# Will this change to a Trainium2 kernel pass its check?

The kernel runs 3 model parts in a row (gptneo, difft, gpt2xl) on the 8 cores of one Trainium2 chip. It is written with Tile and Bass and kept as a source tree under src/, which a build step joins into one file. The check builds it, runs it in the instruction-level simulator with the race detector on, and compares the outputs with a reference. The source before the change passes.

## The change

~~~diff
--- /dev/null
+++ b/src/common/rownorm.py
@@ -0,0 +1,14 @@
+from src.common.ctx import ACT
+def stats(k, x, bn, mv, ln, rs, v, a):
+    dve, act, w = k.dve, k.act, x.shape[1] // 4
+    for j in range(4):
+        last = dve.bn_stats(out=bn[:, j, :], in_=x[:, j * w : j * w + w])
+    last.then_inc(v[0], 1)
+    dve.wait_ge(v[0], v[1] + 1)
+    dve.wait_ge(*a)
+    dve.bn_aggr(out=mv, in_=bn[:]).then_inc(v[0], 1)
+    act.wait_ge(v[0], v[1] + 2)
+    act.activation(out=ln, in_=mv[:, 1:2], func=ACT.Ln, bias=k.m.eps[:, 0:1]).then_inc(a[0], 1)
+    act.wait_ge(a[0], a[1] + 1)
+    act.activation(out=rs, in_=ln, func=ACT.Exp, scale=-0.5).then_inc(a[0], 1)
+
--- /dev/null
+++ b/src/common/softmax.py
@@ -0,0 +1,16 @@
+from src.common.ctx import ACT, ALU, AX
+def exps(k, pe, v, x, out, scale, mx, nm, rs, free):
+    dve, act, w = k.dve, k.act, out[0].shape[1]
+    for h in range(len(out)):
+        dve.wait_ge(pe[0], pe[1] + 1 + h)
+        dve.reduce_max(out=mx[:, h : h + 1], in_=k.bank[4 + h][:, :w], axis=AX.X).then_inc(v[0], 1)
+    dve.wait_ge(v[0], v[1] + len(out))
+    dve.tensor_scalar(out=nm, in0=mx, scalar1=-scale, scalar2=None, op0=ALU.mult).then_inc(v[0], 1)
+    act.wait_ge(v[0], v[1] + len(out) + 1)
+    for pair in free:
+        act.wait_ge(*pair)
+    for h, p in enumerate(out):
+        act.activation(
+            out=p, in_=k.bank[4 + h][:, :w], func=ACT.Exp, scale=scale, bias=nm[:, h : h + 1], accum_out=rs[:, h : h + 1]
+        ).then_inc(x, 1)
+
--- a/src/difft/attn.py
+++ b/src/difft/attn.py
@@ -1,4 +1,5 @@
-from src.common.ctx import ACT, ALU, AX, BF16, G
+from src.common import softmax
+from src.common.ctx import ACT, ALU, BF16, G
 from src.difft.config import E, GROUP_OF, H, SCALE, V
 from src.difft.plan import double, single
 SMALL = {"mx": (0, 2), "nm": (2, 4), "rs": (4, 6), "ri": (6, 8), "co": (8, 10), "ss": (10, 11), "ln": (11, 12), "rstd": (12, 13)}
@@ -6,7 +7,7 @@
     t = double(k, "d_st", i)
     return lambda name: t[:, SMALL[name][0] : SMALL[name][1]]
 def scores(k, at, n, i):
-    m, s, pe, act, dve = k.m, k.s, k.pe, k.act, k.dve
+    m, s, pe = k.m, k.s, k.pe
     w = (i + 1) * 128
     p, st, q, q0 = double(k, "d_p", i), stats(k, i), single(k, "d_q", i), i * 128 if i else 0
     pe.wait_ge(s.rt_v, 4 * (GROUP_OF[i] + 1))
@@ -15,18 +16,9 @@
         out = k.bank[4 + hh]
         pe.matmul(out[:, :w], q[:, hh, q0 : q0 + 128], m.d_k[:, hh, :w], start=True, stop=False)
         pe.matmul(out[:, w - 128 : w], m.identb[:], m.maskd[:], start=False, stop=True).then_inc(s.ds_pe, 1)
-    for hh in range(H):
-        dve.wait_ge(s.ds_pe, 2 * i + 1 + hh)
-        dve.reduce_max(out=st("mx")[:, hh : hh + 1], in_=k.bank[4 + hh][:, :w], axis=AX.X).then_inc(s.ds_v, 1)
-    dve.wait_ge(s.ds_v, 3 * i + 2)
-    dve.tensor_scalar(out=st("nm"), in0=st("mx"), scalar1=-SCALE, scalar2=None, op0=ALU.mult).then_inc(s.ds_v, 1)
-    act.wait_ge(s.ds_v, 3 * i + 3)
-    if i >= 2:
-        act.wait_ge(s.dw_pe, i - 1)
-    for hh in range(H):
-        act.activation(
-            out=p[:, hh, :w], in_=k.bank[4 + hh][:, :w], func=ACT.Exp, scale=SCALE, bias=st("nm")[:, hh : hh + 1], accum_out=st("rs")[:, hh : hh + 1]
-        ).then_inc(s.ds_x, 1)
+    free = [(s.dw_pe, i - 1)] if i >= 2 else []
+    out = [p[:, hh, :w] for hh in range(H)]
+    softmax.exps(k, (s.ds_pe, 2 * i), (s.ds_v, 3 * i), s.ds_x, out, SCALE, st("mx"), st("nm"), st("rs"), free)
 def weights(k, at, n, i):
     m, s, dve = k.m, k.s, k.dve
     w = (i + 1) * 128
--- a/src/gpt2xl/enter.py
+++ b/src/gpt2xl/enter.py
@@ -1,6 +1,6 @@
-from src.common import exchange, own, rows
+from src.common import exchange, own, rownorm, rows
 from src.common.chunks import chunk
-from src.common.ctx import ACT, ALU, G
+from src.common.ctx import ALU, G
 from src.gpt2xl.config import A, B, B_A, B_O, C, D, G_A, P
 from src.order import E
 def send(k, at, n):
@@ -10,25 +10,16 @@
     k.pool.remote_dma_broadcast_einops(m.x3[:, :1536], m.xo[:], s.ag_x, s.txx, repeat="R p f -> S (R p) f")
     return n
 def norm(k, at, n, load):
-    m, s, dve, act = k.m, k.s, k.dve, k.act
+    m, s, dve = k.m, k.s, k.dve
     for pad in (m.x3[:, D:], m.x3n[:, D:], m.x_recv[:, D:], m.qd[:]):
         last = dve.memset(pad, 0.0)
     last.then_inc(s.q_v, 1)
     dve.wait_ge(s.ag_x, exchange.SENDERS)
     dve.tensor_copy(out=m.x3[:, 1536:D], in_=m.x3[:, :64]).then_inc(s.in_v, 1)
-    for j in range(4):
-        if j == 3:
-            dve.wait_ge(s.in_v, 1)
-        last = dve.bn_stats(out=m.x_bn[:, j, :], in_=m.x3[:, j * 400 : j * 400 + 400])
-    last.then_inc(s.in_v, 1)
-    dve.wait_ge(s.in_v, 2)
-    dve.bn_aggr(out=m.x_mv[:], in_=m.x_bn[:]).then_inc(s.in_v, 1)
+    dve.wait_ge(s.in_v, 1)
     if load:
-        act.preload_act_table_set(own.TABLE)
-    act.wait_ge(s.in_v, 3)
-    act.activation(out=m.x_ln[:], in_=m.x_mv[:, 1:2], func=ACT.Ln, bias=m.eps[:, 0:1]).then_inc(s.in_a, 1)
-    act.wait_ge(s.in_a, 1)
-    act.activation(out=m.x_rs[:], in_=m.x_ln[:], func=ACT.Exp, scale=-0.5).then_inc(s.in_a, 1)
+        own.fetch(k, at, n)
+    rownorm.stats(k, m.x3[:, :D], m.x_bn, m.x_mv[:], m.x_ln[:], m.x_rs[:], (s.in_v, 1), (s.in_a, 0))
     dve.wait_ge(s.in_a, 2)
     dve.tensor_scalar(
         out=m.x3n[:, :D], in0=m.x3[:, :D], scalar1=m.x_mv[:, 0:1], scalar2=m.x_rs[:, 0:1], op0=ALU.subtract, op1=ALU.mult
--- a/src/gptneo/attn.py
+++ b/src/gptneo/attn.py
@@ -1,11 +1,12 @@
-from src.common.ctx import ACT, ALU, AX, BF16, G
+from src.common import softmax
+from src.common.ctx import ACT, ALU, BF16, G
 from src.gptneo.config import E, H, SCALE
 def span(t):
     first = max(0, t - 2)
     return first, t - first + 1
 def scores(k, at, n, t):
     nq = at["qk", t]
-    m, s, pe, act, dve = k.m, k.s, k.pe, k.act, k.dve
+    m, s, pe = k.m, k.s, k.pe
     q = (m.q0, m.q1)[t % 2]
     first, nk = span(t)
     w = nk * 128
@@ -17,17 +18,8 @@
         if nk == 3:
             pe.matmul(out[:, :128], m.identb[:], m.maskf[:], start=False, stop=False)
         pe.matmul(out[:, w - 128 : w], m.identb[:], m.maskd[:], start=False, stop=True).then_inc(s.at_pe, 1)
-    for hh in range(H):
-        dve.wait_ge(s.at_pe, 3 * t + 1 + hh)
-        dve.reduce_max(out=m.mx[:, hh : hh + 1], in_=k.bank[4 + hh][:, :w], axis=AX.X).then_inc(s.at_v, 1)
-    dve.wait_ge(s.at_v, 7 * t + 2)
-    dve.wait_ge(s.at_x, 2 * t)
-    dve.tensor_scalar(out=m.nm[:], in0=m.mx[:], scalar1=-SCALE, scalar2=None, op0=ALU.mult).then_inc(s.at_v, 1)
-    act.wait_ge(s.at_v, 7 * t + 3)
-    for hh in range(H):
-        act.activation(
-            out=m.p[:, hh, :w], in_=k.bank[4 + hh][:, :w], func=ACT.Exp, scale=SCALE, bias=m.nm[:, hh : hh + 1], accum_out=m.rs[:, hh : hh + 1]
-        ).then_inc(s.at_x, 1)
+    out = [m.p[:, hh, :w] for hh in range(H)]
+    softmax.exps(k, (s.at_pe, 3 * t), (s.at_v, 7 * t), s.at_x, out, SCALE, m.mx[:], m.nm[:], m.rs[:], [])
 def weights(k, at, n, t):
     m, s, pe, dve = k.m, k.s, k.pe, k.dve
     nk = span(t)[1]
--- a/src/gptneo/norm_in.py
+++ b/src/gptneo/norm_in.py
@@ -1,22 +1,14 @@
+from src.common import rownorm
 from src.common.ctx import ACT, ALU, BF16, G
 from src.common.stream import landed
 from src.gptneo.config import B_A, C, G_A
 from src.loads import J
 def stats(k, at, n, t):
-    m, s, act, dve = k.m, k.s, k.act, k.dve
-    x = (m.xin0, m.xin1)[t % 2]
+    m, s, dve = k.m, k.s, k.dve
     landed(dve, k, J[f"x{t}"])
     dve.wait_ge(s.ln_v, 3 * t)
-    for j in range(4):
-        last = dve.bn_stats(out=m.bn[:, j, :], in_=x[:, j * 512 : j * 512 + 512])
-    last.then_inc(s.ln_v, 1)
-    dve.wait_ge(s.ln_v, 3 * t + 1)
-    dve.wait_ge(s.ln_a, 2 * t)
-    dve.bn_aggr(out=m.mv[:], in_=m.bn[:]).then_inc(s.ln_v, 1)
-    act.wait_ge(s.ln_v, 3 * t + 2)
-    act.activation(out=m.lnv[:], in_=m.mv[:, 1:2], func=ACT.Ln, bias=m.eps[:, 0:1]).then_inc(s.ln_a, 1)
-    act.wait_ge(s.ln_a, 2 * t + 1)
-    act.activation(out=m.rstd[:], in_=m.lnv[:], func=ACT.Exp, scale=-0.5).then_inc(s.ln_a, 1)
+    x = (m.xin0, m.xin1)[t % 2][:]
+    rownorm.stats(k, x, m.bn, m.mv[:], m.lnv[:], m.rstd[:], (s.ln_v, 3 * t), (s.ln_a, 2 * t))
 def scale(k, at, n, t):
     m, s, dve = k.m, k.s, k.dve
     x = (m.xin0, m.xin1)[t % 2]
~~~

## Review

The change drops the wait of dve on s.at_x at 2 * t in src/gptneo/attn.py and replaces a preload in src/gpt2xl/enter.py with own.fetch. What do the remaining parts of src/gptneo/attn.py write, read and wait for around m.nm, m.p and m.rs?

~~~text
$ cat -n src/gptneo/attn.py | sed -n '1,80p'
1	from src.common.ctx import ACT, ALU, AX, BF16, G
2	from src.gptneo.config import E, H, SCALE
3	def span(t):
4	    first = max(0, t - 2)
5	    return first, t - first + 1
6	def scores(k, at, n, t):
7	    nq = at["qk", t]
8	    m, s, pe, act, dve = k.m, k.s, k.pe, k.act, k.dve
9	    q = (m.q0, m.q1)[t % 2]
10	    first, nk = span(t)
11	    w = nk * 128
12	    pe.wait_ge(s.gfree[nq % G], nq // G + 1)
13	    pe.wait_ge(s.at_x, 2 * t)
14	    for hh in range(H):
15	        out = k.bank[4 + hh]
16	        pe.matmul(out[:, :w], q[:, hh, :], m.kT[:, hh, first * 128 : first * 128 + w], start=True, stop=False)
17	        if nk == 3:
18	            pe.matmul(out[:, :128], m.identb[:], m.maskf[:], start=False, stop=False)
19	        pe.matmul(out[:, w - 128 : w], m.identb[:], m.maskd[:], start=False, stop=True).then_inc(s.at_pe, 1)
20	    for hh in range(H):
21	        dve.wait_ge(s.at_pe, 3 * t + 1 + hh)
22	        dve.reduce_max(out=m.mx[:, hh : hh + 1], in_=k.bank[4 + hh][:, :w], axis=AX.X).then_inc(s.at_v, 1)
23	    dve.wait_ge(s.at_v, 7 * t + 2)
24	    dve.wait_ge(s.at_x, 2 * t)
25	    dve.tensor_scalar(out=m.nm[:], in0=m.mx[:], scalar1=-SCALE, scalar2=None, op0=ALU.mult).then_inc(s.at_v, 1)
26	    act.wait_ge(s.at_v, 7 * t + 3)
27	    for hh in range(H):
28	        act.activation(
29	            out=m.p[:, hh, :w], in_=k.bank[4 + hh][:, :w], func=ACT.Exp, scale=SCALE, bias=m.nm[:, hh : hh + 1], accum_out=m.rs[:, hh : hh + 1]
30	        ).then_inc(s.at_x, 1)
31	def weights(k, at, n, t):
32	    m, s, pe, dve = k.m, k.s, k.pe, k.dve
33	    nk = span(t)[1]
34	    dve.wait_ge(s.at_x, 2 * t + 2)
35	    dve.reciprocal(out=m.ri[:], in_=m.rs[:]).then_inc(s.at_v, 1)
36	    dve.wait_ge(s.at_v, 7 * t + 4)
37	    for hh in range(H):
38	        p = m.p[:, hh, : nk * 128]
39	        dve.tensor_scalar(out=p, in0=p, scalar1=m.ri[:, hh : hh + 1], scalar2=None, op0=ALU.mult).then_inc(s.at_v, 1)
40	    pe.wait_ge(s.at_v, 7 * t + 6)
41	    pT = k.bank[6][:].bitcast(BF16)
42	    for hh in range(H):
43	        for j in range(nk):
44	            col = (hh * 3 + j) * 128
45	            last = pe.transpose(pT[:, col : col + 128], m.p[:, hh, j * 128 : j * 128 + 128], m.identb[:])
46	    last.then_inc(s.at_pe, 1)
47	    dve.wait_ge(s.at_pe, 3 * t + 3)
48	    if t:
49	        mix_1 = at["mix", t - 1]
50	        dve.wait_ge(s.gfull[mix_1 % G], mix_1 // G + 1)
51	    dve.tensor_copy(
52	        out=m.pT[:, :, :nk, :], in_=pT[:, : H * 384].rearrange("p (h j q) -> p h j q", h=H, j=3)[:, :, :nk, :]
53	    ).then_inc(s.at_v, 1)
54	def mix(k, at, n, t):
55	    at["mix", t] = n
56	    nv = at["v", t]
57	    m, s, pe, act = k.m, k.s, k.pe, k.act
58	    out = (m.mix0, m.mix1)[t % 2]
59	    first, nk = span(t)
60	    b = n % G
61	    pe.wait_ge(s.at_v, 7 * t + 7)
62	    pe.wait_ge(s.gfree[nv % G], nv // G + 1)
63	    pe.wait_ge(s.gfree[b], n // G)
64	    for hh in range(H):
65	        for j in range(nk):
66	            last = pe.matmul(
67	                k.bank[b][:, hh * 128 : hh * 128 + 128], m.v[:, first + j, hh * E : hh * E + E], m.pT[:, hh, j, :], start=j == 0, stop=j == nk - 1
68	            )
69	    last.then_inc(s.gfull[b], 1)
70	    act.wait_ge(s.gfull[b], n // G + 1)
71	    if t >= 2:
72	        no_2 = at["o", t - 2]
73	        act.wait_ge(s.gfull[no_2 % G], no_2 // G + 1)
74	    act.activation(out=out[:].rearrange("p h e -> p (h e)"), in_=k.bank[b][:, : H * 128], func=ACT.Copy).then_inc(s.gfree[b], 1)
75	    return n + 1
~~~

The lines show m.nm, m.p and m.rs with one copy each, and PE line 13 waits on s.at_x at 2 * t before it fills the banks that dve reads. Which lines define and use own.fetch, own.TABLE, preload_act_table_set and in_v or in_a anywhere in src/?

~~~text
$ grep -rnE 'own\.|def fetch|TABLE|preload_act|in_v\b|in_a\b' src
src/gptneo/exchange.py:19:    ps = own.fold(k, e, (getattr(s, f"a2a_o{g}"), exchange.SENDERS), [m.recv[:, t, :] for t in GROUPS[g]], m.sel16, D, C, A)
src/gptneo/exchange.py:20:    own.add(k, e, x, ps, x)
src/gptneo/exchange.py:21:    own.sums(k, e, q, x, 128, C, mean=True)
src/gptneo/exchange.py:24:    own.centred(k, e, q, x, 128, C, D)
src/gptneo/exchange.py:25:    own.gained(k, e, q, x, 128, C, k.m.vc1[:, G_M : G_M + C], True)
src/gptneo/exchange.py:31:    own.rstd(k, e, q, w, 128, D, True, load)
src/gptneo/exchange.py:32:    h, sent = own.buffer(k, q)
src/gptneo/exchange.py:33:    own.apply(k, e, q, h[:, : C * w].rearrange("p (c t) -> p c t", c=C), 128, C, m.vc1[:, B_M : B_M + C])
src/gptneo/exchange.py:36:    k.pool.wait_ge(s.ex_v, own.DVE * (e + 1))
src/gptneo/out.py:9:    ps = own.fold(k, e, (getattr(s, f"a2a_d{x}"), exchange.SENDERS), [m.recv[:, t, :] for t in tiles], m.sel16, D, C, A, alone)
src/gptneo/out.py:11:    own.add(k, e, m.y0T[:, :, tok], ps, m.res[:, :, tok], alone)
src/schedule.py:45:    k.act.preload_act_table_set(own.TABLE)
src/schedule.py:83:        k, at, n, (own.fetch,), (dprep.cut,), *(down(0, u) for u in range(4)), (dprep.tables,), *(down(1, u) for u in range(5)),
src/schedule.py:100:        (dqkv.turn, 2, kk), (dattn.mix, 2), up(0, 0), (dattn.out, 2), (doproj.tile, 2), up(0, 1), (own.fetch,), (dattn.scores, 3),
src/schedule.py:101:        (dattn.weights, 3), up(0, 2), (dattn.turn, 3), up(0, 3), down(0, 0), (dex.attn_fold, 1), (own.fetch,), (dattn.mix, 3), down(0, 1),
src/schedule.py:107:        (xenter.own_rows,), (load, xplan.value_load, ("xq",)), *((xkeys.turn, u) for u in range(6, 12)), (own.fetch,), (xattn.scores,),
src/schedule.py:111:        k, at, n, down(1, 0), down(1, 1), down(1, 2), (xblocks.oproj,), (own.fetch,), *(down(1, u) for u in range(3, 6)), (xex.attn_out,),
src/common/consts.py:66:    k.dve.tensor_copy(out=k.m.selown[:], in_=k.m.x_core[:, : k.m.selown.shape[1]]).then_inc(k.s.cst_v, 1)
src/common/own.py:4:TABLE = "natural_log_exp_and_others"
src/common/own.py:5:def fetch(k, at, n):
src/common/own.py:6:    k.act.preload_act_table_set(TABLE)
src/common/sems.py:11:    "in_v", "in_a", "q_v", "xa_pe", "xa_v", "xa_a", "f_v", "f_a", "f_r",
src/difft/exchange.py:17:    own.gained(k, E[name], Q[name], x, 128, C, k.m.vc2[:, gain : gain + C])
src/difft/exchange.py:18:    own.sums(k, E[name], Q[name], x, 128, C, mean=False)
src/difft/exchange.py:21:    own.rstd(k, e, q, w, 128, D, False, load)
src/difft/exchange.py:22:    h, sent = own.buffer(k, q)
src/difft/exchange.py:23:    own.scaled(k, e, q, h[:, : C * w].rearrange("p (c t) -> p c t", c=C), 128, C)
src/difft/exchange.py:24:    k.pool.wait_ge(k.s.ex_v, own.DVE * (e + 1))
src/difft/exchange.py:35:    ps = own.fold(k, e, (getattr(s, f"a2a_p{g}"), exchange.SENDERS), recv(k, g), m.sel16, D, C, A)
src/difft/exchange.py:36:    own.add(k, e, x, ps, m.y0T[:, :C, tok])
src/difft/exchange.py:44:    ps = own.fold(k, e, (getattr(s, f"a2a_e{g}"), exchange.SENDERS), recv(k, g), m.sel16, D, C, A, alone=True)
src/difft/exchange.py:45:    own.add(k, e, m.y1T[:, :, t0:t1], ps, m.res[:, :C, tokens(g)], alone=True)
src/gpt2xl/enter.py:8:    n = rows.turn(k, n, m.y1T[:, :, :16], 1536, (s.ex_v, own.DVE * (E["e0"] + 1)), m.xo)
src/gpt2xl/enter.py:18:    dve.tensor_copy(out=m.x3[:, 1536:D], in_=m.x3[:, :64]).then_inc(s.in_v, 1)
src/gpt2xl/enter.py:21:            dve.wait_ge(s.in_v, 1)
src/gpt2xl/enter.py:23:    last.then_inc(s.in_v, 1)
src/gpt2xl/enter.py:24:    dve.wait_ge(s.in_v, 2)
src/gpt2xl/enter.py:25:    dve.bn_aggr(out=m.x_mv[:], in_=m.x_bn[:]).then_inc(s.in_v, 1)
src/gpt2xl/enter.py:27:        act.preload_act_table_set(own.TABLE)
src/gpt2xl/enter.py:28:    act.wait_ge(s.in_v, 3)
(62 lines in all)
~~~

own.fetch in src/common/own.py line 6 makes the same preload as line 27 of src/gpt2xl/enter.py. The change adds src/common/rownorm.py and src/common/softmax.py beside existing modules, and src/build.py joins the tree. How does the joining treat imports, module names and equal function names?

~~~text
$ cat -n src/build.py | sed -n '1,70p'
1	"""Joins the modules under src/ into the graded kernel file: python src/build.py [output file].
2	
3	The modules import each other as usual, by full path: "from src.common.arena import place", "from src.common import arena".
4	The walk starts at src/main.py. In the joined file each module's top-level names get the module's path as a prefix, so two
5	modules may use the same name. Not supported: "import *", imports of src modules inside a function, look-ups of a
6	module's names by string (globals(), getattr on a module), assignments to another module's names.
7	"""
8	import ast
9	import json
10	import sys
11	from pathlib import Path
12	
13	SRC = Path(__file__).resolve().parent
14	NAME = (SRC / "NAME").read_text().strip()
15	FUNCS = (ast.FunctionDef, ast.AsyncFunctionDef, ast.Lambda)
16	COMPS = (ast.ListComp, ast.SetComp, ast.DictComp, ast.GeneratorExp)
17	
18	
19	def path_of(module):
20	    return SRC.parent / (module.replace(".", "/") + ".py")
21	
22	
23	def bound(nodes):
24	    """Names that these statements bind in their own scope."""
25	    out, todo = set(), list(nodes)
26	    while todo:
27	        n = todo.pop()
28	        if isinstance(n, (ast.FunctionDef, ast.AsyncFunctionDef, ast.ClassDef)):
29	            out.add(n.name)
30	        elif isinstance(n, (ast.Import, ast.ImportFrom)):
31	            out |= {(a.asname or a.name).split(".")[0] for a in n.names}
32	        elif isinstance(n, COMPS):
33	            todo += [x for x in ast.walk(n) if isinstance(x, ast.NamedExpr)]
34	        elif not isinstance(n, ast.Lambda):
35	            if isinstance(n, ast.Name) and not isinstance(n.ctx, ast.Load):
36	                out.add(n.id)
37	            if isinstance(n, (ast.ExceptHandler, ast.MatchAs, ast.MatchStar)) and n.name:
38	                out.add(n.name)
39	            todo += ast.iter_child_nodes(n)
40	    return out
41	
42	
43	class Module:
44	    def __init__(self, name):
45	        self.name, self.text = name, path_of(name).read_text()
46	        self.tree = ast.parse(self.text, str(path_of(name)))
47	        self.prefix = "" if name == "src.main" else name.removeprefix("src.").replace(".", "_") + "__"
48	        self.names, self.modules, self.drop, self.edits, self.strong, self.futures = {}, {}, [], [], set(), []
49	        for n in ast.walk(self.tree):
50	            ours = isinstance(n, ast.ImportFrom) and (n.level or (n.module or "").split(".")[0] == "src")
51	            ours = ours or isinstance(n, ast.Import) and any(a.name.split(".")[0] == "src" for a in n.names)
52	            if ours and (n not in self.tree.body or getattr(n, "level", 0)):
53	                sys.exit(f"{path_of(name)}:{n.lineno}: import src modules at the top of the file, by full path")
54	            if ours:
55	                self.drop.append(n)
56	                for a in n.names:
57	                    if isinstance(n, ast.Import):
58	                        if not a.asname:
59	                            sys.exit(f"{path_of(name)}:{n.lineno}: write 'import {a.name} as x'")
60	                        self.modules[a.asname] = a.name
61	                    elif path_of(f"{n.module}.{a.name}").exists():
62	                        self.modules[a.asname or a.name] = f"{n.module}.{a.name}"
63	                    else:
64	                        self.names[a.asname or a.name] = (n.module, a.name, n.lineno)
65	            elif isinstance(n, ast.ImportFrom) and n.module == "__future__":
66	                self.drop.append(n)
67	        self.own = bound(n for n in self.tree.body if n not in self.drop)
68	        self.imports = list(dict.fromkeys([m for m, _, _ in self.names.values()] + list(self.modules.values())))
69	
70	    def resolve(self, name, at):
~~~

src/build.py gives the names of each module except src.main a path prefix, and its first half separates modules from names. Which order of rows, stages and turns does src/schedule.py give to the gptneo functions that the change touches?

~~~text
$ cat -n src/schedule.py | sed -n '1,80p'
1	from src import layout, sections
2	from src.common import consts, own, rows, stream
3	from src.common.ctx import G
4	from src.difft import attn as dattn
5	from src.difft import exchange as dex
6	from src.difft import ffn as dffn
7	from src.difft import oproj as doproj
8	from src.difft import plan as dplan
9	from src.difft import prep as dprep
10	from src.difft import qkv as dqkv
11	from src.gpt2xl import attn as xattn
12	from src.gpt2xl import blocks as xblocks
13	from src.gpt2xl import enter as xenter
14	from src.gpt2xl import exchange as xex
15	from src.gpt2xl import keys as xkeys
16	from src.gpt2xl import plan as xplan
17	from src.gpt2xl import qkv as xqkv
18	from src.gptneo import attn, exchange, ffn, norm_in, oproj, own_in, plan, qkv
19	from src.gptneo import config as neo
20	from src.gptneo import out as neo_out
21	from src.loads import J
22	from src.order import E
23	def run(k):
24	    layout.take(k)
25	    with sections.section(k):
26	        at = {}
27	        n = front(k, at)
28	        n = feed(k, at, n)
29	        n = difft(k, at, n)
30	        gpt2xl(k, at, n)
31	        sections.finish(k)
32	    sections.store(k)
33	def go(k, at, n, *steps):
34	    for step, *args in steps:
35	        after = step(k, at, n, *args)
36	        n = n if after is None else after
37	    return n
38	def load(k, at, n, make, *slots):
39	    stream.issue(k, J, make(k, *([(k.s.gfull[at[j] % G], at[j] // G + 1)] for j in slots)))
40	def front(k, at):
41	    first, rest = plan.loads(k, consts.loads(k))
42	    stream.issue(k, J, first)
43	    k.pid = k.sp.partition_id()
44	    stream.issue(k, J, rest(dplan.small(k) + xplan.small(k)))
45	    k.act.preload_act_table_set(own.TABLE)
46	    consts.fill(k)
47	    n = go(k, at, 0, (norm_in.stats, 0))
48	    consts.build(k)
49	    n = go(k, at, n, (norm_in.scale, 0), (norm_in.turn, 0, 0), (norm_in.turn, 0, 1))
50	    for t in range(neo.T):
51	        steps = [
52	            (norm_in.stats, t + 1), (qkv.queries, t), (attn.scores, t - 1), (norm_in.scale, t + 1), (qkv.keys, t), (norm_in.turn, t + 1, 0),
53	            (attn.weights, t - 1), (qkv.values, t), (attn.mix, t - 1), (norm_in.turn, t + 1, 1), (oproj.tile, t - 1),
54	        ]
55	        steps = [s for s in steps if 0 <= s[1] < neo.T]
56	        if t == 2:
57	            steps += [(consts.vectors, i) for i in range(6)]
58	        if t == 3:
59	            steps.insert(2, (consts.settle,))
60	            steps.insert(4, (own_in.load, 0))
61	            steps.insert(8, (own_in.load, 1))
62	            steps.insert(11, (exchange.attn_fold, 0))
63	            steps.append((exchange.attn_centre, 0))
64	        if t == 4:
65	            steps = [
66	                (qkv.queries, 4), (exchange.attn_norm, 0, False), (qkv.keys, 4), (attn.scores, 3), (qkv.values, 4), (attn.weights, 3), (attn.mix, 3),
67	                (oproj.tile, 3),
68	            ]
69	        n = go(k, at, n, *steps)
70	    return n
71	def feed(k, at, n):
72	    half, down = (lambda g, j, i: (ffn.up, g, j, i)), (lambda g, u: (ffn.down, g, u))
73	    up = lambda g, *js: [half(g, j, i) for j in js for i in range(2)]
74	    bulk = lambda k, end: dplan.attention_loads(k, end) + xplan.query_loads(k, end)
75	    q, kk = 0, 1
76	    n = go(
77	        k, at, n, (attn.scores, 4), *up(0, 0), (attn.weights, 4), (attn.mix, 4), (oproj.tile, 4), (load, bulk, ("o", 4)),
78	        half(0, 1, 0), (exchange.attn_fold, 1), half(0, 1, 1), (exchange.attn_centre, 1), half(0, 2, 0), (exchange.attn_norm, 1, True),
79	        half(0, 2, 1), half(0, 3, 0), (exchange.attn_fold, 2), half(0, 3, 1), (exchange.attn_centre, 2), half(1, 0, 0),
80	        (exchange.attn_norm, 2, True), half(1, 0, 1), *up(1, 1, 2, 3), *up(2, *range(4)), (load, dplan.gate_loads, ("up", 2)),
~~~

The search for in_v and in_a listed 62 lines and stopped at 40, so the last lines of src/gpt2xl/enter.py stay open. Which lines of the whole file use ACT, act and the row statistics after the part that the change moves?

~~~text
$ cat -n src/gpt2xl/enter.py | sed -n '1,70p'
1	from src.common import exchange, own, rows
2	from src.common.chunks import chunk
3	from src.common.ctx import ACT, ALU, G
4	from src.gpt2xl.config import A, B, B_A, B_O, C, D, G_A, P
5	from src.order import E
6	def send(k, at, n):
7	    m, s = k.m, k.s
8	    n = rows.turn(k, n, m.y1T[:, :, :16], 1536, (s.ex_v, own.DVE * (E["e0"] + 1)), m.xo)
9	    rows.complete(k.pool, k, n - 1)
10	    k.pool.remote_dma_broadcast_einops(m.x3[:, :1536], m.xo[:], s.ag_x, s.txx, repeat="R p f -> S (R p) f")
11	    return n
12	def norm(k, at, n, load):
13	    m, s, dve, act = k.m, k.s, k.dve, k.act
14	    for pad in (m.x3[:, D:], m.x3n[:, D:], m.x_recv[:, D:], m.qd[:]):
15	        last = dve.memset(pad, 0.0)
16	    last.then_inc(s.q_v, 1)
17	    dve.wait_ge(s.ag_x, exchange.SENDERS)
18	    dve.tensor_copy(out=m.x3[:, 1536:D], in_=m.x3[:, :64]).then_inc(s.in_v, 1)
19	    for j in range(4):
20	        if j == 3:
21	            dve.wait_ge(s.in_v, 1)
22	        last = dve.bn_stats(out=m.x_bn[:, j, :], in_=m.x3[:, j * 400 : j * 400 + 400])
23	    last.then_inc(s.in_v, 1)
24	    dve.wait_ge(s.in_v, 2)
25	    dve.bn_aggr(out=m.x_mv[:], in_=m.x_bn[:]).then_inc(s.in_v, 1)
26	    if load:
27	        act.preload_act_table_set(own.TABLE)
28	    act.wait_ge(s.in_v, 3)
29	    act.activation(out=m.x_ln[:], in_=m.x_mv[:, 1:2], func=ACT.Ln, bias=m.eps[:, 0:1]).then_inc(s.in_a, 1)
30	    act.wait_ge(s.in_a, 1)
31	    act.activation(out=m.x_rs[:], in_=m.x_ln[:], func=ACT.Exp, scale=-0.5).then_inc(s.in_a, 1)
32	    dve.wait_ge(s.in_a, 2)
33	    dve.tensor_scalar(
34	        out=m.x3n[:, :D], in0=m.x3[:, :D], scalar1=m.x_mv[:, 0:1], scalar2=m.x_rs[:, 0:1], op0=ALU.subtract, op1=ALU.mult
35	    ).then_inc(s.in_v, 1)
36	def pick(k, at, n):
37	    m, s, pe, dve = k.m, k.s, k.pe, k.dve
38	    cols = lambda first, c: m.vc3[:, first : first + c].unsqueeze(2).to_broadcast([P, c, B])
39	    pe.wait_ge(s.in_v, 4)
40	    for half, c0 in enumerate((0, 8)):
41	        b, here = n % G, min(8, C - c0)
42	        pe.wait_ge(s.gfree[b], n // G)
43	        for j in range(here):
44	            last = pe.matmul(k.bank[b][:, j * B : j * B + B], chunk(m.x3n[:], D, c0 + j), m.selx, start=True, stop=True)
45	        last.then_inc(s.gfull[b], 1)
46	        dve.wait_ge(s.gfull[b], n // G + 1)
47	        dve.wait_ge(s.in_v, 4 + half)
48	        ps = k.bank[b][:, : here * B].rearrange("p (c t) -> p c t", c=here)
49	        dve.tensor_tensor(out=m.x_ta[:, :here], in0=ps, in1=cols(G_A + c0, here), op=ALU.mult).then_inc(s.gfree[b], 1)
50	        dve.wait_ge(s.gfree[b], n // G + 1)
51	        dve.tensor_tensor(out=m.x_h[:, c0 : c0 + here, :], in0=m.x_ta[:, :here], in1=cols(B_A + c0, here), op=ALU.add).then_inc(s.in_v, 1)
52	        n += 1
53	    return n
54	def own_rows(k, at, n):
55	    m, s, pe, dve, b = k.m, k.s, k.pe, k.dve, n % G
56	    pe.wait_ge(s.gfree[b], n // G)
57	    for c in range(C):
58	        last = pe.matmul(k.bank[b][:, c * A : c * A + A], chunk(m.x3[:], D, c), m.selown[:], start=True, stop=True)
59	    last.then_inc(s.gfull[b], 1)
60	    dve.wait_ge(s.gfull[b], n // G + 1)
61	    bias = m.vc3[:, B_O : B_O + C].unsqueeze(2).to_broadcast([P, C, A])
62	    dve.tensor_tensor(out=m.x_own[:], in0=k.bank[b][:, : C * A].rearrange("p (c t) -> p c t", c=C), in1=bias, op=ALU.add).then_inc(s.gfree[b], 1)
63	    return n + 1
~~~

The diff shows only part of src/gptneo/norm_in.py. Who reads m.mv, m.bn, m.lnv and m.rstd in this file, and does its stats function still need m, act or ACT after the change?

~~~text
$ cat -n src/gptneo/norm_in.py | sed -n '1,60p'
1	from src.common.ctx import ACT, ALU, BF16, G
2	from src.common.stream import landed
3	from src.gptneo.config import B_A, C, G_A
4	from src.loads import J
5	def stats(k, at, n, t):
6	    m, s, act, dve = k.m, k.s, k.act, k.dve
7	    x = (m.xin0, m.xin1)[t % 2]
8	    landed(dve, k, J[f"x{t}"])
9	    dve.wait_ge(s.ln_v, 3 * t)
10	    for j in range(4):
11	        last = dve.bn_stats(out=m.bn[:, j, :], in_=x[:, j * 512 : j * 512 + 512])
12	    last.then_inc(s.ln_v, 1)
13	    dve.wait_ge(s.ln_v, 3 * t + 1)
14	    dve.wait_ge(s.ln_a, 2 * t)
15	    dve.bn_aggr(out=m.mv[:], in_=m.bn[:]).then_inc(s.ln_v, 1)
16	    act.wait_ge(s.ln_v, 3 * t + 2)
17	    act.activation(out=m.lnv[:], in_=m.mv[:, 1:2], func=ACT.Ln, bias=m.eps[:, 0:1]).then_inc(s.ln_a, 1)
18	    act.wait_ge(s.ln_a, 2 * t + 1)
19	    act.activation(out=m.rstd[:], in_=m.lnv[:], func=ACT.Exp, scale=-0.5).then_inc(s.ln_a, 1)
20	def scale(k, at, n, t):
21	    m, s, dve = k.m, k.s, k.dve
22	    x = (m.xin0, m.xin1)[t % 2]
23	    dve.wait_ge(s.ln_a, 2 * t + 2)
24	    if t:
25	        for j in (at["h", t - 1, 0], at["h", t - 1, 1]):
26	            dve.wait_ge(s.gfull[j % G], j // G + 1)
27	    dve.tensor_scalar(out=m.xn[:], in0=x[:], scalar1=m.mv[:, 0:1], scalar2=m.rstd[:, 0:1], op0=ALU.subtract, op1=ALU.mult).then_inc(s.ln_v, 1)
28	def turn(k, at, n, t, half):
29	    at["h", t, half] = n
30	    m, s, pe = k.m, k.s, k.pe
31	    h = (m.h1_0, m.h1_1)[t % 2]
32	    b = n % G
33	    pe.wait_ge(s.ln_v, 3 * t + 3)
34	    if n >= G:
35	        pe.wait_ge(s.gfree[b], n // G)
36	    bank = k.bank[b][:].bitcast(BF16)
37	    for j in range(8):
38	        c = half * 8 + j
39	        last = pe.transpose(bank[:, j * 128 : j * 128 + 128], m.xn[:].rearrange("t (p c) -> t c p", c=C)[:, c, :], m.identb[:])
40	    last.then_inc(s.gfull[b], 1)
41	    eng = k.dve if half else k.act
42	    eng.wait_ge(s.gfull[b], n // G + 1)
43	    if t >= 2:
44	        v2 = at["v", t - 2]
45	        eng.wait_ge(s.gfull[v2 % G], v2 // G + 1)
46	    for j in range(8):
47	        c = half * 8 + j
48	        src, gain, bias = bank[:, j * 128 : j * 128 + 128], m.vc1[:, G_A + c : G_A + c + 1], m.vc1[:, B_A + c : B_A + c + 1]
49	        if half:
50	            last = eng.tensor_scalar(out=h[:, c, :], in0=src, scalar1=gain, scalar2=bias, op0=ALU.mult, op1=ALU.add)
51	        else:
52	            last = eng.activation(out=h[:, c, :], in_=src, func=ACT.Identity, scale=gain, bias=bias)
53	    last.then_inc(s.gfree[b], 1)
54	    return n + 1
~~~

The diff shows only part of src/difft/attn.py. Which of its lines 1 to 80 use AX, act and dve, and which counts of s.ds_v, s.ds_x and s.dw_pe do the readers wait for?

~~~text
$ cat -n src/difft/attn.py | sed -n '1,80p'
1	from src.common.ctx import ACT, ALU, AX, BF16, G
2	from src.difft.config import E, GROUP_OF, H, SCALE, V
3	from src.difft.plan import double, single
4	SMALL = {"mx": (0, 2), "nm": (2, 4), "rs": (4, 6), "ri": (6, 8), "co": (8, 10), "ss": (10, 11), "ln": (11, 12), "rstd": (12, 13)}
5	def stats(k, i):
6	    t = double(k, "d_st", i)
7	    return lambda name: t[:, SMALL[name][0] : SMALL[name][1]]
8	def scores(k, at, n, i):
9	    m, s, pe, act, dve = k.m, k.s, k.pe, k.act, k.dve
10	    w = (i + 1) * 128
11	    p, st, q, q0 = double(k, "d_p", i), stats(k, i), single(k, "d_q", i), i * 128 if i else 0
12	    pe.wait_ge(s.rt_v, 4 * (GROUP_OF[i] + 1))
13	    pe.wait_ge(s.ds_x, 2 * i)
14	    for hh in range(H):
15	        out = k.bank[4 + hh]
16	        pe.matmul(out[:, :w], q[:, hh, q0 : q0 + 128], m.d_k[:, hh, :w], start=True, stop=False)
17	        pe.matmul(out[:, w - 128 : w], m.identb[:], m.maskd[:], start=False, stop=True).then_inc(s.ds_pe, 1)
18	    for hh in range(H):
19	        dve.wait_ge(s.ds_pe, 2 * i + 1 + hh)
20	        dve.reduce_max(out=st("mx")[:, hh : hh + 1], in_=k.bank[4 + hh][:, :w], axis=AX.X).then_inc(s.ds_v, 1)
21	    dve.wait_ge(s.ds_v, 3 * i + 2)
22	    dve.tensor_scalar(out=st("nm"), in0=st("mx"), scalar1=-SCALE, scalar2=None, op0=ALU.mult).then_inc(s.ds_v, 1)
23	    act.wait_ge(s.ds_v, 3 * i + 3)
24	    if i >= 2:
25	        act.wait_ge(s.dw_pe, i - 1)
26	    for hh in range(H):
27	        act.activation(
28	            out=p[:, hh, :w], in_=k.bank[4 + hh][:, :w], func=ACT.Exp, scale=SCALE, bias=st("nm")[:, hh : hh + 1], accum_out=st("rs")[:, hh : hh + 1]
29	        ).then_inc(s.ds_x, 1)
30	def weights(k, at, n, i):
31	    m, s, dve = k.m, k.s, k.dve
32	    w = (i + 1) * 128
33	    p, st = double(k, "d_p", i), stats(k, i)
34	    dve.wait_ge(s.ds_x, 2 * i + 2)
35	    dve.reciprocal(out=st("ri"), in_=st("rs")).then_inc(s.ds_w, 1)
36	    dve.wait_ge(s.ds_w, 4 * i + 1)
37	    dve.tensor_tensor(out=st("co"), in0=st("ri"), in1=m.cutv[:], op=ALU.mult).then_inc(s.ds_w, 1)
38	    dve.wait_ge(s.ds_w, 4 * i + 2)
39	    dve.tensor_scalar(out=p[:, 0, :w], in0=p[:, 0, :w], scalar1=st("co")[:, 0:1], scalar2=None, op0=ALU.mult).then_inc(s.ds_w, 1)
40	    dve.wait_ge(s.ds_w, 4 * i + 3)
41	    dve.scalar_tensor_tensor(
42	        out=p[:, 1, :w], in0=p[:, 1, :w], scalar=st("co")[:, 1:2], in1=p[:, 0, :w], op0=ALU.mult, op1=ALU.add
43	    ).then_inc(s.ds_w, 1)
44	def turn(k, at, n, i):
45	    m, s, pe, dve = k.m, k.s, k.pe, k.dve
46	    p, dst = double(k, "d_p", i), single(k, "d_pT", i)
47	    pT = k.bank[6][:].bitcast(BF16)
48	    pe.wait_ge(s.ds_w, 4 * i + 4)
49	    pe.wait_ge(s.dw_v, i)
50	    for j in range(i + 1):
51	        last = pe.transpose(pT[:, j * 128 : j * 128 + 128], p[:, 1, j * 128 : j * 128 + 128], m.identb[:])
52	    last.then_inc(s.dw_pe, 1)
53	    dve.wait_ge(s.dw_pe, i + 1)
54	    if i:
55	        mix_1 = at["dm", i - 1]
56	        dve.wait_ge(s.gfull[mix_1 % G], mix_1 // G + 1)
57	    dve.tensor_copy(out=dst[:, : i + 1, :].rearrange("p j q -> p (j q)"), in_=pT[:, : (i + 1) * 128]).then_inc(s.dw_v, 1)
58	def mix(k, at, n, i):
59	    at["dm", i] = n
60	    nv = at["dv", GROUP_OF[i]]
61	    m, s, pe, act, dve = k.m, k.s, k.pe, k.act, k.dve
62	    b = n % G
63	    src, st = single(k, "d_pT", i), stats(k, i)
64	    pe.wait_ge(s.dw_v, i + 1)
65	    pe.wait_ge(s.gfree[nv % G], nv // G + 1)
66	    pe.wait_ge(s.gfree[b], n // G)
67	    out = k.bank[b][:, :V]
68	    for j in range(i + 1):
69	        last = pe.matmul(out, src[:, j, :], m.d_v[:, j, :], start=j == 0, stop=j == i)
70	    last.then_inc(s.gfull[b], 1)
71	    act.wait_ge(s.gfull[b], n // G + 1)
72	    act.wait_ge(s.dm_a, 3 * i)
73	    act.activation(out=single(k, "d_sq", i)[:], in_=out, func=ACT.Square, accum_out=st("ss")).then_inc(s.dm_a, 1)
74	    act.wait_ge(s.dm_a, 3 * i + 1)
75	    act.activation(out=st("ln"), in_=st("ss"), func=ACT.Ln, scale=1.0 / V, bias=m.eps[:, 0:1]).then_inc(s.dm_a, 1)
76	    act.wait_ge(s.dm_a, 3 * i + 2)
77	    if i:
78	        mix_1 = at["dm", i - 1]
79	        act.wait_ge(s.gfree[mix_1 % G], mix_1 // G + 1)
80	    act.activation(out=st("rstd"), in_=st("ln"), func=ACT.Exp, scale=-0.5).then_inc(s.dm_a, 1)
~~~

own_rows and pick need no ACT or act, and the counts of s.ln_v, s.at_v and s.ds_v keep their terms. Hazards to follow are the wait of dve on s.in_a at 0, the lost wait on s.at_x, and the width taken from a shape. The listing of src/gpt2xl/enter.py showed where s.in_v and s.in_a count there. Which other lines of src/ increment, clear or wait for in_v, in_a, at_x or at_pe?

~~~text
$ grep -rnE '\b(in_v|in_a|at_x|at_pe|ag_x)\b' src
src/gptneo/attn.py:13:    pe.wait_ge(s.at_x, 2 * t)
src/gptneo/attn.py:19:        pe.matmul(out[:, w - 128 : w], m.identb[:], m.maskd[:], start=False, stop=True).then_inc(s.at_pe, 1)
src/gptneo/attn.py:21:        dve.wait_ge(s.at_pe, 3 * t + 1 + hh)
src/gptneo/attn.py:24:    dve.wait_ge(s.at_x, 2 * t)
src/gptneo/attn.py:30:        ).then_inc(s.at_x, 1)
src/gptneo/attn.py:34:    dve.wait_ge(s.at_x, 2 * t + 2)
src/gptneo/attn.py:46:    last.then_inc(s.at_pe, 1)
src/gptneo/attn.py:47:    dve.wait_ge(s.at_pe, 3 * t + 3)
src/gptneo/qkv.py:31:        act.wait_ge(s.at_pe, 3 * (t - 2) + 2)
src/common/sems.py:6:    "at_pe", "at_v", "at_x",
src/common/sems.py:11:    "in_v", "in_a", "q_v", "xa_pe", "xa_v", "xa_a", "f_v", "f_a", "f_r",
src/common/sems.py:18:    "ag_x", "a2a_x0", "ag_g", "a2a_x1",
src/gpt2xl/plan.py:73:    return cache(k, "k", "x_k1", (PAIRS // 2, PAIRS), [*gate, (k.s.ag_x, 16)])
src/gpt2xl/enter.py:10:    k.pool.remote_dma_broadcast_einops(m.x3[:, :1536], m.xo[:], s.ag_x, s.txx, repeat="R p f -> S (R p) f")
src/gpt2xl/enter.py:17:    dve.wait_ge(s.ag_x, exchange.SENDERS)
src/gpt2xl/enter.py:18:    dve.tensor_copy(out=m.x3[:, 1536:D], in_=m.x3[:, :64]).then_inc(s.in_v, 1)
src/gpt2xl/enter.py:21:            dve.wait_ge(s.in_v, 1)
src/gpt2xl/enter.py:23:    last.then_inc(s.in_v, 1)
src/gpt2xl/enter.py:24:    dve.wait_ge(s.in_v, 2)
src/gpt2xl/enter.py:25:    dve.bn_aggr(out=m.x_mv[:], in_=m.x_bn[:]).then_inc(s.in_v, 1)
src/gpt2xl/enter.py:28:    act.wait_ge(s.in_v, 3)
src/gpt2xl/enter.py:29:    act.activation(out=m.x_ln[:], in_=m.x_mv[:, 1:2], func=ACT.Ln, bias=m.eps[:, 0:1]).then_inc(s.in_a, 1)
src/gpt2xl/enter.py:30:    act.wait_ge(s.in_a, 1)
src/gpt2xl/enter.py:31:    act.activation(out=m.x_rs[:], in_=m.x_ln[:], func=ACT.Exp, scale=-0.5).then_inc(s.in_a, 1)
src/gpt2xl/enter.py:32:    dve.wait_ge(s.in_a, 2)
src/gpt2xl/enter.py:35:    ).then_inc(s.in_v, 1)
src/gpt2xl/enter.py:39:    pe.wait_ge(s.in_v, 4)
src/gpt2xl/enter.py:47:        dve.wait_ge(s.in_v, 4 + half)
src/gpt2xl/enter.py:51:        dve.tensor_tensor(out=m.x_h[:, c0 : c0 + here, :], in0=m.x_ta[:, :here], in1=cols(B_A + c0, here), op=ALU.add).then_inc(s.in_v, 1)
src/gpt2xl/qkv.py:11:    pe.wait_ge(s.in_v, 6)
~~~

The diff takes the widths from x.shape[1], where the old row statistics had 512 and 400, and from out[0].shape[1], where the old exponentials had the computed w. Which lines place xin0, xin1, x3, x_bn, bn, p, nm and rs, with which shapes?

~~~text
$ grep -rnE '"(xin0|xin1|x3|x_bn|x_mv|x_ln|x_rs|bn|mv|lnv|rstd|d_p|d_st|p|nm|mx|rs|x_recv)"|\b(xin0|xin1|x3|x_bn|bn|d_st|lnv) *=' src
src/gptneo/plan.py:10:        ("xin0", [128, D], BF16), ("xin1", [128, D], BF16), ("xn", [128, D], BF16),
src/gptneo/plan.py:13:        ("p", [128, H, 384], BF16), ("pT", [128, H, 3, 128], BF16), ("mix0", [128, H, 128], BF16), ("mix1", [128, H, 128], BF16),
src/gptneo/plan.py:14:        ("bn", [128, 4, 6], F32), ("mv", [128, 2], F32), ("lnv", [128, 1], F32), ("rstd", [128, 1], F32),
src/gptneo/plan.py:15:        ("mx", [128, H], F32), ("nm", [128, H], F32), ("rs", [128, H], F32), ("ri", [128, H], F32),
src/difft/attn.py:4:SMALL = {"mx": (0, 2), "nm": (2, 4), "rs": (4, 6), "ri": (6, 8), "co": (8, 10), "ss": (10, 11), "ln": (11, 12), "rstd": (12, 13)}
src/difft/attn.py:6:    t = double(k, "d_st", i)
src/difft/attn.py:11:    p, st, q, q0 = double(k, "d_p", i), stats(k, i), single(k, "d_q", i), i * 128 if i else 0
src/difft/attn.py:20:        dve.reduce_max(out=st("mx")[:, hh : hh + 1], in_=k.bank[4 + hh][:, :w], axis=AX.X).then_inc(s.ds_v, 1)
src/difft/attn.py:22:    dve.tensor_scalar(out=st("nm"), in0=st("mx"), scalar1=-SCALE, scalar2=None, op0=ALU.mult).then_inc(s.ds_v, 1)
src/difft/attn.py:28:            out=p[:, hh, :w], in_=k.bank[4 + hh][:, :w], func=ACT.Exp, scale=SCALE, bias=st("nm")[:, hh : hh + 1], accum_out=st("rs")[:, hh : hh + 1]
src/difft/attn.py:33:    p, st = double(k, "d_p", i), stats(k, i)
src/difft/attn.py:35:    dve.reciprocal(out=st("ri"), in_=st("rs")).then_inc(s.ds_w, 1)
src/difft/attn.py:46:    p, dst = double(k, "d_p", i), single(k, "d_pT", i)
src/difft/attn.py:80:    act.activation(out=st("rstd"), in_=st("ln"), func=ACT.Exp, scale=-0.5).then_inc(s.dm_a, 1)
src/difft/attn.py:83:        out=double(k, "d_mix", i)[:], in0=out, scalar=st("rstd"), in1=m.ghb[:], op0=ALU.mult, op1=ALU.mult
src/layout.py:21:        ("cutv", [128, 2], F32), ("x_core", [128, 8], F32), ("selown", [128, xl.A], BF16), ("x3", [128, xl.WIDE], BF16),
src/layout.py:35:    arena.row(k, recv + 16384, ("x_recv", [xl.B, xl.WIDE], BF16))
src/loads.py:2:    "x0", "cst", "g_a", "b_a", "wq", "x1", "wk", "wv", "own0", "own1", "own2", "own3", "own4", "x2", "wo", "x3",
src/gpt2xl/plan.py:25:        ("x_ta", [128, 8, B], F32), ("x3n", [128, WIDE], BF16), ("x_h", [P, C, B], BF16), ("x_bn", [128, 4, 6], F32), ("x_mv", [128, 2], F32),
src/gpt2xl/plan.py:26:        ("x_ln", [128, 1], F32), ("x_rs", [128, 1], F32), ("x_own", [P, C, A], F32), ("x_qkv", [128, 6, B], F32),
src/gpt2xl/plan.py:28:        *((f"x_{v}", [PAIRS, 2 * H], F32) for v in ("mx", "m2", "nm", "r", "t", "es", "den", "ri", "psf")),
~~~

The shapes of xin0 and x3 rest on named constants D and WIDE. Other code may already use shape on slices of tiles. Which lines of src/ read .shape of an AP, and which values do D and WIDE take in the config files, so that w in the new stats becomes 512 and 400?

~~~text
$ grep -rnE '\.shape\b|WIDE\b.*=|^D\b|, D\b.* = |1600' src
src/gptneo/config.py:2:T, D, C = 5, 2048, 16
src/gptneo/exchange.py:30:    w = x.shape[2]
src/sections.py:8:    k.rows.append(k.nc.dram_tensor("rows3", [8, 6, 1600], BF16))
src/common/rows.py:11:    src = k.bank[b][: out.shape[0], :width]
src/common/rows.py:19:    p, chunks, tok = yT.shape
src/common/rows.py:45:    n = turn(k, n, yT, k.rows[j].shape[2], (k.s.ex_v, 10 * (e + 1)), k.m.yrow[:], [(k.s.txy, exchange.READ * j)] if j else [])
src/common/rows.py:49:    tok, width = yT.shape[2], k.rows[j].shape[2]
src/common/consts.py:66:    k.dve.tensor_copy(out=k.m.selown[:], in_=k.m.x_core[:, : k.m.selown.shape[1]]).then_inc(k.s.cst_v, 1)
src/common/consts.py:70:    n, width = rows.shape
src/common/own.py:35:    n = x.shape[2]
src/common/own.py:46:    n = x.shape[2]
src/common/own.py:72:    n = x.shape[2]
src/common/own.py:82:    n = h.shape[2]
src/common/own.py:93:    n = h.shape[2]
src/common/chunks.py:2:RUNS = 1600
src/common/exchange.py:7:    free = "t d" if len(src.shape) == 3 else "d"
src/difft/config.py:2:T, D, C = 4, 1536, 12
src/gpt2xl/config.py:2:B, D, P, C = 48, 1600, 128, 13
src/gpt2xl/config.py:3:WIDE, HALF = C * P, D % P
~~~

D is 2048 for gptneo; gpt2xl has D of 1600, so w becomes 1600 // 4. A wait on s.in_a at 0 is new in the gpt2xl norm, where the old lines had none; the gptneo lines held such a wait at t of 0. What does the check report for the changed kernel?

## Verdict

1. The change moves row statistics and score exponentials into shared functions; src/build.py prefixes names, so equal names do not collide. The old AX uses in both attn files and ACT in enter.py lay in moved lines.
2. Weightiest risk: src/gptneo/attn.py line 24 goes, so dve could overwrite m.nm while act still reads it. src/schedule.py lines 52 to 53, 66 and 77 run weights(t-1) before scores(t). Line 34 of src/gptneo/attn.py makes dve wait for s.at_x at 2(t-1)+2 = 2t, the dropped value. PE line 13 repeats it before the matmuls that dve awaits. Closed.
3. m.p and m.rs: act still waits for s.at_v at 7t+3, after reciprocal and pT copy of row t-1. Per row, 3+4 = 7 increments. Closed.
4. difft: 3i+2, 3i+3 and the s.dw_pe wait at i-1 stay. Closed.
5. gpt2xl: s.in_v counts copy 1, bn_stats 2, bn_aggr 3, as before; the wait at 1 precedes all four bn_stats. The copy stands ahead on dve, so no cycle. The s.in_a wait at 0 is met at once; src/gptneo/norm_in.py line 14 has the like at t = 0. own.fetch is the same preload.
6. Widths: 2048/4 = 512, 1600/4 = 400. out[0].shape[1] is w if an integer index drops its axis: likely, not shown. Open, weighed small.

Forecast: passes.

## The check

~~~text
tile_stack_gptneo_difft_gpt2xl.py: 43 modules, 1849 lines
Relative error of output 0 in the simulator: 4.185e-03
Relative error of output 1 in the simulator: 6.024e-03
Relative error of output 2 in the simulator: 7.269e-03
1 passed
~~~

## What the pass rests on

The check printed 1 passed, with relative errors of 4.185e-03, 6.024e-03 and 7.269e-03. What does the check report when dve in weights of src/gptneo/attn.py no longer waits for s.at_x at 2 * t + 2, the wait that covers the dropped one?

The change drops the wait for s.at_x at 2 * t before m.nm is rewritten. In weights of src/gptneo/attn.py, dve waits for s.at_x at 2 * t + 2, which for the row before is the same count, so act has finished reading m.nm. The same wait orders the accum_out writes of act into m.rs before reciprocal reads m.rs, and the writes into m.p before dve scales m.p. Without it, nothing read orders reciprocal of row 0 after the two exponentials: the waits in scale of row 2 concern earlier work. It should be a data race.

~~~diff
--- a/src/gptneo/attn.py
+++ b/src/gptneo/attn.py
@@ -23,7 +23,6 @@
 def weights(k, at, n, t):
     m, s, pe, dve = k.m, k.s, k.pe, k.dve
     nk = span(t)[1]
-    dve.wait_ge(s.at_x, 2 * t + 2)
     dve.reciprocal(out=m.ri[:], in_=m.rs[:]).then_inc(s.at_v, 1)
     dve.wait_ge(s.at_v, 7 * t + 4)
     for hh in range(H):
~~~

The race detector likely stops the run with RaceCondition on m.rs, between an act exponential with accum_out in softmax.exps and the dve reciprocal in weights of src/gptneo/attn.py, at row 0.

~~~text
tile_stack_gptneo_difft_gpt2xl.py: 43 modules, 1848 lines
E   concourse.bass_interp.WorkerRaceCondition: Worker process crashed during simulation: 1 (exit code 1), 2 (exit code 1), 3 (exit code 1), 4 (exit code 1), 5 (exit code 1), 6 (exit code 1), 7 (exit code 1), 8 (exit code 1)
E   Worker 1 raised bass_rust.RaceCondition: Single-core race (core 0)
E   READ(timed_kernel/rs_166) without proper synchronization with prior op WRITE(timed_kernel/rs_166) which is Activation instruction #25, but this READ is only synchronized with Activation instructions through #24.
E   Prior Instruction I-645 : ACT Activation wait:S[at_v]>=3 out=[dt.bfloat16@timed_kernel/p_156_set:[[768, 128], [1, 128]], dt.float32@timed_kernel/rs_166_set:[[2, 128], [1, 1]]] in=[dt.float32@psum_set+2048:[[4096, 128], [1, 128]], dt.float32@timed_kernel/nm_165_set:[[2, 128], [1, 1]], 0.0884, 0] func=ActivationFunctionType.Exp  update:S[at_x]++1 layer=timed_kernel
E   Current Instruction I-706 : DVE Reciprocal out=[dt.float32@timed_kernel/ri_167_set:[[2, 128], [1, 2]]] in=[dt.float32@timed_kernel/rs_166_set:[[2, 128], [1, 2]]]  update:S[at_v]++1 layer=timed_kernel
E   Prior WRITE AP: PhysicalAccessPattern(ap=[[2, 128], [1, 1]], offset=0, dtype=dt.float32, dynamic_ap_info=None, memref='timed_kernel/rs_166', memsetref='timed_kernel/rs_166_set', shape_register=None, bass_ap=None)
E   Current READ AP: PhysicalAccessPattern(ap=[[2, 128], [1, 2]], offset=0, dtype=dt.float32, dynamic_ap_info=None, memref='timed_kernel/rs_166', memsetref='timed_kernel/rs_166_set', shape_register=None, bass_ap=None)
E   Shadow view of prior WRITE:258
E   Shadow view of current READ:263
E   Prior Instruction Traceback:
E     File "test_sim_stack_gptneo_difft_gpt2xl.py", line 1161, in test_tile_stack_gptneo_difft_gpt2xl
E       _rtest()
E     File "test_sim_stack_gptneo_difft_gpt2xl.py", line 867, in test_tile_stack_gptneo_difft_gpt2xl
E       _ret = tile_stack_gptneo_difft_gpt2xl_kernel(tc, ins, outs)
E     File "src/main.py:9, in tile_stack_gptneo_difft_gpt2xl_kernel
E       schedule__run(common_ctx__Ctx(tc, ins, outs))
E     File "src/schedule.py:27, in schedule__run
E       n = schedule__front(k, at)
E     File "src/schedule.py:69, in schedule__front
E       n = schedule__go(k, at, n, *steps)
E     File "src/schedule.py:35, in schedule__go
E       after = step(k, at, n, *args)
E     File "src/gptneo/attn.py:22, in gptneo_attn__scores
E       common_softmax__exps(k, (s.at_pe, 3 * t), (s.at_v, 7 * t), s.at_x, out, gptneo_config__SCALE, m.mx[:], m.nm[:], m.rs[:], [])
E     File "src/common/softmax.py:13, in common_softmax__exps
E       act.activation(
E   Current Instruction Traceback:
E     File "test_sim_stack_gptneo_difft_gpt2xl.py", line 1161, in test_tile_stack_gptneo_difft_gpt2xl
E       _rtest()
E     File "test_sim_stack_gptneo_difft_gpt2xl.py", line 867, in test_tile_stack_gptneo_difft_gpt2xl
E       _ret = tile_stack_gptneo_difft_gpt2xl_kernel(tc, ins, outs)
E     File "src/main.py:9, in tile_stack_gptneo_difft_gpt2xl_kernel
E       schedule__run(common_ctx__Ctx(tc, ins, outs))
E     File "src/schedule.py:27, in schedule__run
E       n = schedule__front(k, at)
E     File "src/schedule.py:69, in schedule__front
E       n = schedule__go(k, at, n, *steps)
E     File "src/schedule.py:35, in schedule__go
E       after = step(k, at, n, *args)
E     File "src/gptneo/attn.py:26, in gptneo_attn__weights
E       dve.reciprocal(out=m.ri[:], in_=m.rs[:]).then_inc(s.at_v, 1)
E   caused by RuntimeError: in instruction I-706: OpDebugInfo(OpDebugInfoData { op_name: None, tensorizer_id: None, filename: Some("tile_stack_gptneo_difft_gpt2xl.py"), lineno: Some(1465), bass_funcname: Some("gptneo_attn__weights"), kernel_name: Some("test_tile_stack_gptneo_difft_gpt2xl:timed_kernel"), 
E   (The other workers' errors are in this exception's `raised`, and on stderr.)
1 failed
~~~

## Why

The dropped dve wait for s.at_x at 2 * t stood before m.nm is rewritten in src/gptneo/attn.py. Other waits carry that order: weights of row t-1 runs before scores of row t and makes dve wait for the same count, and PE waits for it before the matmuls that dve awaits. The changed kernel printed 1 passed. Without the wait in weights, the check reported RaceCondition on m.rs: the dve reciprocal was unsynchronized with an act exponential of row 0, which also reads m.nm. The runs do not isolate the order on m.nm, since the PE wait remained and the reported race is on m.rs.

In these runs, the kernel passed without the extra wait before m.nm while dve in weights waited for both exponentials before reciprocal, and raced on m.rs when that wait was removed too.

Read before the verdict: src/gptneo/attn.py:1-80, src/build.py:1-70, src/schedule.py:1-80, src/gpt2xl/enter.py:1-70, src/gptneo/norm_in.py:1-60, src/difft/attn.py:1-80.
